# Will this change to a Trainium2 kernel pass its check?

The kernel runs 3 model parts in a row (ditxl, bertb, codegen350) on the 8 cores of one Trainium2 chip. It is written with Tile and Bass and kept as a source tree under src/, which a build step joins into one file. The check builds it, runs it in the instruction-level simulator with the race detector on, and compares the outputs with a reference. The source before the change passes.

## The change

~~~diff
--- a/src/ditxl/gates.py
+++ b/src/ditxl/gates.py
@@ -1,25 +1,19 @@
-from concourse import mybir
 from src.ditxl.config import CHUNK, MY_T
-ALU = mybir.AluOpType
 GATES = ((18, "dgate2"), (45, "dgate5"))
-def pool(c):
-    g, a, s = c.pool, c.a, c.s
-    g.wait_ge(s.m_dve, 6)
-    for f in range(6):
-        for i in range(3):
-            k = GATES[f // 3][0] + 3 * (f % 3) + i
-            t = g.tensor_scalar(a["dg_rep"][:, 3 * f + i, :], a["ones_b"][:, 0:MY_T], a["dmod"][:, k : k + 1], None, op0=ALU.mult)
-        t.then_inc(s.g_pool, 1)
+def dve(c):
+    c.dve.drain()
+    c.dve.tensor_copy(c.a["dmod_b"][:], c.a["dmod"][:]).then_inc(c.s.m_dve, 1)
 def pe(c, banks):
-    c.pe.wait_ge(c.s.const, 3)
+    c.pe.wait_ge(c.s.m_dve, 7)
     c.pe.wait_ge(c.s.v_dve, 4)
     for f in range(6):
-        c.pe.wait_ge(c.s.g_pool, f + 1)
         if f >= len(banks):
             c.pe.wait_ge(c.s.g_act, f + 1 - len(banks))
         ps = c.a.bank(banks[f % len(banks)])
         for i in range(3):
-            last = c.pe.matmul(ps[0:MY_T, 128 * i : 128 * i + 128], c.a["dg_rep"][:, 3 * f + i, :], c.a["id_b"][:], start=True, stop=True)
+            k = GATES[f // 3][0] + 3 * (f % 3) + i
+            column = c.a["dmod_b"][:, k : k + 1].to_broadcast([128, MY_T])
+            last = c.pe.matmul(ps[0:MY_T, 128 * i : 128 * i + 128], column, c.a["id_b"][:], start=True, stop=True)
         last.then_inc(c.s.g_pe, 1)
 def act(c, banks):
     for f in range(6):
--- a/src/ditxl/layer.py
+++ b/src/ditxl/layer.py
@@ -28,9 +28,7 @@
     mod.second_send(c)
     qkv.value_pool(c)
     attn.mix_send(c, 0)
-    gates.pool(c)
     attn.mix_send(c, 1)
-    proj.pool_residual(c)
     mlp.pad(c)
     proj.pool_rstd(c)
     proj.send(c)
@@ -43,7 +41,7 @@
     ln1.columns_pe(c)
     steps(c, ATTN_PE, {"Q": qkv.pair_pe, "V": qkv.value_pe, "S": attn.scores_pe, "T": attn.turn_pe, "M": mod.second_pe, "X": attn.mix_pe})
     warm(c, 8, c.a["dw_qkv"][:, 0, :, :].rearrange("p w e -> p (w e)"))
-    gates.pe(c, (6, 7))
+    gates.pe(c, (6, 7, 1))
     proj.pe(c)
     mlp.up_pe(c)
     steps(c, MLP, {"D": mlp.down_pe, "U": mlp.sum_pe})
@@ -53,7 +51,7 @@
         ln1.tile_act(c, n)
     ln1.columns_out(c, (2, 5, 8), True)
     steps(c, ATTN_ACT, {"Q": qkv.pair_out, "V": qkv.value_out, "E": attn.exp_act})
-    gates.act(c, (6, 7))
+    gates.act(c, (6, 7, 1))
     proj.act(c)
     preload(c, AF.Gelu_apprx_tanh)
     mlp.up_act(c)
@@ -72,6 +70,7 @@
     table = {"Q": qkv.pair_out, "S": attn.max_dve, "T": attn.turn_dve, "M": mod.second_dve, "X": attn.mix_dve}
     table["N"] = lambda c: mod.total(c, 18, 54, "dmod_all2", c.s.rx_mod2)
     steps(c, ATTN_DVE, table)
+    gates.dve(c)
     proj.dve(c)
     steps(c, MLP, {"D": lambda c, i: mlp.down_out(c, i, 0), "U": mlp.sum_dve})
 
--- a/src/ditxl/loads.py
+++ b/src/ditxl/loads.py
@@ -44,7 +44,7 @@
     pid = c.sp.partition_id()
     load("own1", a["dx_own"][0:48, :], x["ditxl_x"][bass.ds(pid * 48 + HALF, 48), :])
     load("own0", a["dx_own"][48:96, :], x["ditxl_x"][bass.ds(pid * 48, 48), :])
-    load("bo", a["dbo"][:], x["ditxl_b_o"][:].partition_broadcast(MY_T))
+    load("bo", a["dbo"][:], x["ditxl_b_o"][:].partition_broadcast(1))
     load("bd", a["dbd"][:], x["ditxl_b_down"][:].partition_broadcast(MY_T))
     issue_parts(c, AT, "w_up", 3, a["dw_up"][:], x["ditxl_w_up"][:, :].rearrange("(k p) c -> p k c", p=128))
     wd = x["ditxl_w_down"]
--- a/src/ditxl/plan.py
+++ b/src/ditxl/plan.py
@@ -10,15 +10,15 @@
         [("dqk", (72, 2, 2, T), BF), ("dv", (128, 6, 2, E + 1), BF), ("dpT", (128, 2, 6, T), BF), ("dp", (128, 4, T), BF)],
         [("dh2_all", (128, 8, KT * MY_T), BF), ("dhidT", (128, 5, T), BF), ("dsend", (128, 6, D), BF)],
     ],
-    "kt": [[("dg_rep", (128, 18, MY_T), BF), ("dgap", (128, 576), BF),
+    "kt": [[("dgap", (128, 2304), BF),
             ("dgate2", (MY_T, D), F32), ("dgate5", (MY_T, D), F32), ("dx1", (MY_T, D), F32)]],
     "act": [[
         ("dy", (MY_T, D), BF),
         ("dcond", (128, 2), BF), ("dtanh", (128, 2), F32), ("dsilu", (128, 2), BF),
-        ("dmod_part", (128, 54), F32), ("dmod_all", (128, 8, 18), F32), ("dmod_all2", (128, 8, 36), F32), ("dmod", (128, 54), F32),
+        ("dmod_part", (128, 54), F32), ("dmod_all", (128, 8, 18), F32), ("dmod_all2", (128, 8, 36), F32), ("dmod", (128, 54), F32), ("dmod_b", (128, 54), BF),
         ("dst", (128, 6, 18), F32), ("dmv", (128, 6, 2), F32), ("drstd", (128, 6), F32), ("dnb", (128, 6), F32), ("dbq", (72, 2), F32),
         ("dnmax", (128, 12), F32), ("drinv", (MY_T, 16), F32), ("dbv", (128, MY_E), BF),
-        ("dx_own", (MY_T, D), BF), ("dbo", (MY_T, D), BF), ("dbd", (MY_T, D), BF),
+        ("dx_own", (MY_T, D), BF), ("dbo", (1, D), BF), ("dbd", (MY_T, D), BF),
         ("dxn2", (MY_T, D), BF), ("dmix", (MY_T, 8, MY_E), BF), ("dmix_all", (MY_T, 8, MY_E), BF),
         ("dmixT", (128, KT * MY_T), BF), ("dh2T", (128, KT * MY_T), BF),
         ("dtmp", (MY_T, CHUNK), F32),
--- a/src/ditxl/proj.py
+++ b/src/ditxl/proj.py
@@ -21,14 +21,15 @@
     for i, ks in enumerate(HALVES):
         transposes(c.nc, turned(c, 4 + i, ks), [mix[:, 128 * k : 128 * k + 128] for k in ks], a["id_b"]).then_inc(s.p_pe, 1)
     c.pe.wait_ge(s.s_exp, 12)
-    for n in names("wo", 3):
+    for n in (*names("wo", 3), "bo"):
         c.pe.wait_ge(*landed(c, AT[n]))
     for n in range(3):
         for k in range(KT):
             if n == 0 and k in (0, 5):
                 c.pe.wait_ge(s.p_act if k else s.p_dve, 1)
-            last = c.pe.matmul(a.bank(1 + n)[0:MY_T, 0:CHUNK], a["dmixT"][:, tile(k)], a["dw_o"][:, k, at(n)], start=k == 0, stop=k == KT - 1)
-        last.then_inc(s.p_pe, 1)
+            c.pe.matmul(a.bank(1 + n)[0:MY_T, 0:CHUNK], a["dmixT"][:, tile(k)], a["dw_o"][:, k, at(n)], start=k == 0, stop=False)
+        bias = a["dbo"][:, at(n)]
+        c.pe.matmul(a.bank(1 + n)[0:MY_T, 0:CHUNK], a["ones_b"][0:1, 0:MY_T], bias, start=False, stop=True).then_inc(s.p_pe, 1)
     c.pe.wait_ge(s.g_act, 6)
     for n in range(3):
         c.pe.wait_ge(s.p_dve, 3 + n)
@@ -49,13 +50,6 @@
         else:
             last = c.dve.tensor_scalar(a["dh2T"][:, tile(k)], piece_bank(c, n)[:, tile(i)], gain, bias, op0=ALU.mult, op1=ALU.add)
     last.then_inc(c.s.p_act if n == 1 else c.s.p_dve, 1)
-def pool_residual(c):
-    c.pool.wait_ge(c.s.g_act, 3)
-    for n in ("bo", "own1", "own0"):
-        c.pool.wait_ge(*landed(c, AT[n]))
-    c.pool.tensor_tensor(c.a["dx1"][:], c.a["dgate2"][:], c.a["dbo"][:], ALU.mult)
-    c.pool.drain()
-    c.pool.tensor_tensor(c.a["dx1"][:], c.a["dx1"][:], c.a["dx_own"][:], ALU.add).then_inc(c.s.p_pool, 1)
 def pool_rstd(c):
     c.pool.wait_ge(c.s.p_dve, 2)
     norms.rstd(c, c.a["drstd"][0:MY_T, 0:1], c.a["dmv"][0:MY_T, 0, 1:2], EPS).then_inc(c.s.p_pool, 1)
@@ -63,18 +57,20 @@
     a, s, v = c.a, c.s, c.dve
     v.wait_ge(s.p_pe, 1)
     v.tensor_copy(a["dmixT"][:, 0 : 5 * MY_T], turned(c, 4, HALVES[0])).then_inc(s.p_dve, 1)
-    v.wait_ge(s.p_pool, 1)
+    v.wait_ge(s.g_act, 3)
+    for n in ("own1", "own0"):
+        v.wait_ge(*landed(c, AT[n]))
     st, mv = a["dst"][0:MY_T, 0, :], a["dmv"][0:MY_T, 0, :]
     for n in range(3):
         v.wait_ge(s.p_pe, 3 + n)
         v.tensor_tensor(a["dtmp"][:], a.bank(1 + n)[0:MY_T, 0:CHUNK], a["dgate2"][:, at(n)], ALU.mult)
         v.drain()
-        v.tensor_tensor(a["dx1"][:, at(n)], a["dtmp"][:], a["dx1"][:, at(n)], ALU.add)
+        v.tensor_tensor(a["dx1"][:, at(n)], a["dtmp"][:], a["dx_own"][:, at(n)], ALU.add)
         v.drain()
         v.bn_stats(st[:, 6 * n : 6 * n + 6], a["dx1"][:, at(n)])
     v.drain()
     v.bn_aggr(mv, st).then_inc(s.p_dve, 1)
-    v.wait_ge(s.p_pool, 2)
+    v.wait_ge(s.p_pool, 1)
     for n in range(3):
         norms.shift_scale(c.nc, a["dxn2"][:, at(n)], a["dx1"][:, at(n)], mv[:, 0:1], a["drstd"][0:MY_T, 0:1]).then_inc(s.p_dve, 1)
     piece_out(c, 0)
~~~

## Review

The change moves gate columns from the pool engine to a broadcast matmul operand, adds bank 1 to the gate banks, folds the output bias into the projection and resizes tiles. The question for layer.py is the order of steps on each engine, and what stands ahead of the gate and projection steps.

~~~text
$ cat -n src/ditxl/layer.py | sed -n '1,76p'
1	from src.common import consts
2	from concourse import mybir
3	from src.common.blocks import preload, warm
4	from src.common.order import steps
5	from src.bertb import loads as bertb
6	from src.ditxl import attn, gates, ln1, loads, mlp, mod, proj, qkv
7	AF = mybir.ActivationFunctionType
8	SENDS = 10
9	MLP = "D0 D1 D2 U0 U1 U2"
10	ATTN_PE = "Q0 Q1 S0 S1 Q2 T0 S2 Q3 T1 S3 T2 S4 M T3 S5 V0 T4 S6 V1 T5 S7 V2 T6 S8 V3 T7 S9 V4 T8 S10 V5 T9 S11 X0 T10 T11 X1"
11	ATTN_ACT = "Q0 E0 Q2 E1 E2 E3 E4 E5 V0 E6 V1 E7 V2 E8 V3 E9 V4 E10 V5 E11"
12	ATTN_DVE = "Q1 S0 S1 T0 S2 Q3 T1 S3 T2 S4 M T3 S5 T4 S6 T5 S7 T6 S8 T7 S9 T8 S10 T9 S11 X0 T10 T11 X1 N"
13	def run(c):
14	    loads.first(c)
15	    bertb.early(c)
16	    pool(c)
17	    pe(c)
18	    act(c)
19	    dve(c)
20	def pool(c):
21	    consts.make(c)
22	    qkv.ones(c)
23	    for n in range(2):
24	        ln1.tile_pool(c, n)
25	    mod.first_send(c)
26	    for n in range(2, 6):
27	        ln1.tile_pool(c, n)
28	    mod.second_send(c)
29	    qkv.value_pool(c)
30	    attn.mix_send(c, 0)
31	    gates.pool(c)
32	    attn.mix_send(c, 1)
33	    proj.pool_residual(c)
34	    mlp.pad(c)
35	    proj.pool_rstd(c)
36	    proj.send(c)
37	    mlp.residual(c)
38	    mlp.down_send(c)
39	    c.pool.wait_ge(c.s.tx, SENDS * c.pool.remote_dma_broadcast_local_sem_inc)
40	def pe(c):
41	    mod.first_pe(c)
42	    mod.pack_pe(c)
43	    ln1.columns_pe(c)
44	    steps(c, ATTN_PE, {"Q": qkv.pair_pe, "V": qkv.value_pe, "S": attn.scores_pe, "T": attn.turn_pe, "M": mod.second_pe, "X": attn.mix_pe})
45	    warm(c, 8, c.a["dw_qkv"][:, 0, :, :].rearrange("p w e -> p (w e)"))
46	    gates.pe(c, (6, 7))
47	    proj.pe(c)
48	    mlp.up_pe(c)
49	    steps(c, MLP, {"D": mlp.down_pe, "U": mlp.sum_pe})
50	def act(c):
51	    mod.silu_act(c)
52	    for n in range(6):
53	        ln1.tile_act(c, n)
54	    ln1.columns_out(c, (2, 5, 8), True)
55	    steps(c, ATTN_ACT, {"Q": qkv.pair_out, "V": qkv.value_out, "E": attn.exp_act})
56	    gates.act(c, (6, 7))
57	    proj.act(c)
58	    preload(c, AF.Gelu_apprx_tanh)
59	    mlp.up_act(c)
60	    for i in range(3):
61	        mlp.down_out(c, i, 1)
62	def dve(c):
63	    mod.silu_dve(c)
64	    for n in range(2):
65	        ln1.tile_dve(c, n)
66	    mod.first_dve(c)
67	    mod.pack_dve(c)
68	    for n in range(2, 6):
69	        ln1.tile_dve(c, n)
70	    mod.total(c, 0, 18, "dmod_all", c.s.rx_mod)
71	    ln1.columns_out(c, (0, 1, 3, 4, 6, 7), False)
72	    table = {"Q": qkv.pair_out, "S": attn.max_dve, "T": attn.turn_dve, "M": mod.second_dve, "X": attn.mix_dve}
73	    table["N"] = lambda c: mod.total(c, 18, 54, "dmod_all2", c.s.rx_mod2)
74	    steps(c, ATTN_DVE, table)
75	    proj.dve(c)
76	    steps(c, MLP, {"D": lambda c, i: mlp.down_out(c, i, 0), "U": mlp.sum_dve})
~~~

The layer.py lines show gates.pe then proj.pe on PE, gates.act then proj.act on ACT, and mlp.pad after attn.mix_send on POOL. The question is how proj.py orders banks and counters.

~~~text
$ cat -n src/ditxl/proj.py | sed -n '1,80p'
1	from concourse import mybir
2	from src.common import exchange, norms
3	from src.common.blocks import transposes
4	from src.common.stream import landed, names
5	from src.ditxl.config import CHUNK, EPS, KT, MY_T
6	from src.ditxl.loads import AT
7	ALU, AF = mybir.AluOpType, mybir.ActivationFunctionType
8	HALVES = (range(0, 5), range(5, KT))
9	PIECES = (6, 7, 4)
10	def at(n):
11	    return slice(CHUNK * n, CHUNK * n + CHUNK)
12	def tile(k):
13	    return slice(MY_T * k, MY_T * k + MY_T)
14	def turned(c, bank, ks):
15	    return c.a.bank16(bank)[:, 0 : MY_T * len(ks)]
16	def pe(c):
17	    a, s = c.a, c.s
18	    mix = a["dmix_all"][:].rearrange("p r f -> p (r f)")
19	    c.pe.wait_ge(s.rx_mix, 2 * exchange.PER_SEND)
20	    c.pe.wait_ge(s.t_ev, 12)
21	    for i, ks in enumerate(HALVES):
22	        transposes(c.nc, turned(c, 4 + i, ks), [mix[:, 128 * k : 128 * k + 128] for k in ks], a["id_b"]).then_inc(s.p_pe, 1)
23	    c.pe.wait_ge(s.s_exp, 12)
24	    for n in names("wo", 3):
25	        c.pe.wait_ge(*landed(c, AT[n]))
26	    for n in range(3):
27	        for k in range(KT):
28	            if n == 0 and k in (0, 5):
29	                c.pe.wait_ge(s.p_act if k else s.p_dve, 1)
30	            last = c.pe.matmul(a.bank(1 + n)[0:MY_T, 0:CHUNK], a["dmixT"][:, tile(k)], a["dw_o"][:, k, at(n)], start=k == 0, stop=k == KT - 1)
31	        last.then_inc(s.p_pe, 1)
32	    c.pe.wait_ge(s.g_act, 6)
33	    for n in range(3):
34	        c.pe.wait_ge(s.p_dve, 3 + n)
35	        ins = [a["dxn2"][:, 128 * k : 128 * k + 128] for k in range(3 * n, 3 * n + 3)]
36	        for i, t in enumerate(ins):
37	            last = transposes(c.nc, piece_bank(c, n)[:, tile(i)], [t], a["perm"])
38	        last.then_inc(s.p_pe, 1)
39	def piece_bank(c, n):
40	    return c.a.bank16(PIECES[n])[:, 0 : 3 * MY_T]
41	def piece_out(c, n):
42	    a = c.a
43	    (c.act if n == 1 else c.dve).wait_ge(c.s.p_pe, 6 + n)
44	    for i in range(3):
45	        k = 3 * n + i
46	        gain, bias = a["dmod"][:, 36 + k : 37 + k], a["dmod"][:, 27 + k : 28 + k]
47	        if n == 1:
48	            last = c.act.activation(a["dh2T"][:, tile(k)], piece_bank(c, n)[:, tile(i)], AF.Identity, bias=bias, scale=gain)
49	        else:
50	            last = c.dve.tensor_scalar(a["dh2T"][:, tile(k)], piece_bank(c, n)[:, tile(i)], gain, bias, op0=ALU.mult, op1=ALU.add)
51	    last.then_inc(c.s.p_act if n == 1 else c.s.p_dve, 1)
52	def pool_residual(c):
53	    c.pool.wait_ge(c.s.g_act, 3)
54	    for n in ("bo", "own1", "own0"):
55	        c.pool.wait_ge(*landed(c, AT[n]))
56	    c.pool.tensor_tensor(c.a["dx1"][:], c.a["dgate2"][:], c.a["dbo"][:], ALU.mult)
57	    c.pool.drain()
58	    c.pool.tensor_tensor(c.a["dx1"][:], c.a["dx1"][:], c.a["dx_own"][:], ALU.add).then_inc(c.s.p_pool, 1)
59	def pool_rstd(c):
60	    c.pool.wait_ge(c.s.p_dve, 2)
61	    norms.rstd(c, c.a["drstd"][0:MY_T, 0:1], c.a["dmv"][0:MY_T, 0, 1:2], EPS).then_inc(c.s.p_pool, 1)
62	def dve(c):
63	    a, s, v = c.a, c.s, c.dve
64	    v.wait_ge(s.p_pe, 1)
65	    v.tensor_copy(a["dmixT"][:, 0 : 5 * MY_T], turned(c, 4, HALVES[0])).then_inc(s.p_dve, 1)
66	    v.wait_ge(s.p_pool, 1)
67	    st, mv = a["dst"][0:MY_T, 0, :], a["dmv"][0:MY_T, 0, :]
68	    for n in range(3):
69	        v.wait_ge(s.p_pe, 3 + n)
70	        v.tensor_tensor(a["dtmp"][:], a.bank(1 + n)[0:MY_T, 0:CHUNK], a["dgate2"][:, at(n)], ALU.mult)
71	        v.drain()
72	        v.tensor_tensor(a["dx1"][:, at(n)], a["dtmp"][:], a["dx1"][:, at(n)], ALU.add)
73	        v.drain()
74	        v.bn_stats(st[:, 6 * n : 6 * n + 6], a["dx1"][:, at(n)])
75	    v.drain()
76	    v.bn_aggr(mv, st).then_inc(s.p_dve, 1)
77	    v.wait_ge(s.p_pool, 2)
78	    for n in range(3):
79	        norms.shift_scale(c.nc, a["dxn2"][:, at(n)], a["dx1"][:, at(n)], mv[:, 0:1], a["drstd"][0:MY_T, 0:1]).then_inc(s.p_dve, 1)
80	    piece_out(c, 0)
~~~

The question for gates.py is what the ACT half of the gates reads, writes and increments, and under which waits.

~~~text
$ cat -n src/ditxl/gates.py | sed -n '1,28p'
1	from concourse import mybir
2	from src.ditxl.config import CHUNK, MY_T
3	ALU = mybir.AluOpType
4	GATES = ((18, "dgate2"), (45, "dgate5"))
5	def pool(c):
6	    g, a, s = c.pool, c.a, c.s
7	    g.wait_ge(s.m_dve, 6)
8	    for f in range(6):
9	        for i in range(3):
10	            k = GATES[f // 3][0] + 3 * (f % 3) + i
11	            t = g.tensor_scalar(a["dg_rep"][:, 3 * f + i, :], a["ones_b"][:, 0:MY_T], a["dmod"][:, k : k + 1], None, op0=ALU.mult)
12	        t.then_inc(s.g_pool, 1)
13	def pe(c, banks):
14	    c.pe.wait_ge(c.s.const, 3)
15	    c.pe.wait_ge(c.s.v_dve, 4)
16	    for f in range(6):
17	        c.pe.wait_ge(c.s.g_pool, f + 1)
18	        if f >= len(banks):
19	            c.pe.wait_ge(c.s.g_act, f + 1 - len(banks))
20	        ps = c.a.bank(banks[f % len(banks)])
21	        for i in range(3):
22	            last = c.pe.matmul(ps[0:MY_T, 128 * i : 128 * i + 128], c.a["dg_rep"][:, 3 * f + i, :], c.a["id_b"][:], start=True, stop=True)
23	        last.then_inc(c.s.g_pe, 1)
24	def act(c, banks):
25	    for f in range(6):
26	        c.act.wait_ge(c.s.g_pe, f + 1)
27	        out = c.a[GATES[f // 3][1]][:, CHUNK * (f % 3) : CHUNK * (f % 3) + CHUNK]
28	        c.act.copy(out, c.a.bank(banks[f % len(banks)])[0:MY_T, 0:CHUNK]).then_inc(c.s.g_act, 1)
~~~

The proj.py and gates.py lines set the counters p_dve, p_act, p_pool and g_act. The counter m_dve is waited for at 6 in the old gates and at 7 in the new. The question for mod.py is how m_dve is counted up and when dmod is complete.

~~~text
$ cat -n src/ditxl/mod.py | sed -n '1,73p'
1	from concourse import mybir
2	from src.common import exchange
3	from src.common.blocks import transposes
4	from src.common.stream import landed
5	from src.bertb.config import COL_Q as BERT_Q, SCALE as BERT_SCALE
6	from src.ditxl.config import COL_MOD, COL_Q, SCALE
7	from src.ditxl.loads import AT, ROWS
8	ALU, AF, X = mybir.AluOpType, mybir.ActivationFunctionType, mybir.AxisListType
9	PARTS = ((slice(0, 128), slice(0, 1)), (slice(0, 16), slice(1, 2)))
10	def silu_act(c):
11	    c.act.wait_ge(*landed(c, AT["cond"]))
12	    c.act.wait_ge(*landed(c, AT["cond16"]))
13	    for p, i in PARTS:
14	        c.act.activation(c.a["dtanh"][p, i], c.a["dcond"][p, i], AF.Tanh, scale=0.5).then_inc(c.s.m_act, 1)
15	def silu_dve(c):
16	    c.dve.wait_ge(c.s.m_act, 2)
17	    for p, i in PARTS:
18	        t = c.a["dtanh"][p, i]
19	        c.dve.tensor_scalar(t, t, 1.0, 0.5, op0=ALU.add, op1=ALU.mult)
20	    c.dve.drain()
21	    for p, i in PARTS:
22	        last = c.dve.tensor_tensor(c.a["dsilu"][p, i], c.a["dtanh"][p, i], c.a["dcond"][p, i], ALU.mult)
23	    last.then_inc(c.s.m_dve, 1)
24	def part(c, lo, hi, bank):
25	    ps, a = c.a.bank(bank), c.a
26	    for w, (p, i) in zip(("dw_mod", "dw_mod16"), PARTS):
27	        for m in range(lo, hi):
28	            first, end = i.start == 0 and m == lo, i.start == 1
29	            last = c.pe.matmul(ps[:, m : m + 1], a[w][:, 128 * m : 128 * m + 128], a["dsilu"][p, i], start=first, stop=end, skip_group_check=True)
30	    last.then_inc(c.s.m_pe, 1)
31	def first_pe(c):
32	    c.pe.wait_ge(c.s.m_dve, 1)
33	    c.pe.wait_ge(*landed(c, AT["mod"]))
34	    c.pe.wait_ge(*landed(c, AT["mod16"]))
35	    part(c, 0, 18, 0)
36	def pack_pe(c):
37	    for n in ROWS:
38	        c.pe.wait_ge(*landed(c, AT[n]))
39	    c.pe.wait_ge(c.s.const, 2)
40	    transposes(c.nc, c.a.bank16(1)[:, 0:152], [c.a["rows"][:], c.a["rows2"][:]], c.a["id_b"]).then_inc(c.s.m_pe, 1)
41	def first_dve(c):
42	    c.dve.wait_ge(c.s.m_pe, 1)
43	    c.dve.tensor_copy(c.a["dmod_part"][:, 0:18], c.a.bank(0)[:, 0:18]).then_inc(c.s.m_dve, 1)
44	def first_send(c):
45	    c.pool.wait_ge(c.s.m_dve, 2)
46	    exchange.gather(c, c.a["dmod_all"][:], c.a["dmod_part"][:, 0:18], c.s.rx_mod)
47	def pack_dve(c):
48	    cols = c.a["cols"]
49	    c.dve.wait_ge(c.s.m_pe, 2)
50	    c.dve.tensor_copy(cols[:], c.a.bank16(1)[:, 0:128])
51	    c.dve.tensor_copy(c.a["cols2"][:], c.a.bank16(1)[:, 128:152])
52	    c.dve.drain()
53	    c.dve.tensor_scalar(cols[:, BERT_Q : BERT_Q + 6], cols[:, BERT_Q : BERT_Q + 6], BERT_SCALE, None, op0=ALU.mult)
54	    for at in (COL_MOD + 9, COL_MOD + 36):
55	        c.dve.tensor_scalar(cols[:, at : at + 9], cols[:, at : at + 9], 1.0, None, op0=ALU.add)
56	    c.dve.tensor_scalar(c.a["dbq"][:], cols[0:72, COL_Q : COL_Q + 2], SCALE, None, op0=ALU.mult).then_inc(c.s.m_dve, 1)
57	def total(c, lo, hi, name, rx):
58	    a, v = c.a, c.dve
59	    v.wait_ge(rx, exchange.PER_SEND)
60	    v.tensor_reduce(a["dmod"][:, lo:hi], a[name][:].rearrange("p r m -> p m r"), X.X, ALU.add)
61	    v.drain()
62	    v.tensor_tensor(a["dmod"][:, lo:hi], a["dmod"][:, lo:hi], a["cols"][:, COL_MOD + lo : COL_MOD + hi], ALU.add).then_inc(c.s.m_dve, 1)
63	def second_pe(c):
64	    c.pe.wait_ge(*landed(c, AT["mod_b"]))
65	    c.pe.wait_ge(*landed(c, AT["mod16_b"]))
66	    c.pe.wait_ge(c.s.q_dve, 4)
67	    part(c, 18, 54, 7)
68	def second_dve(c):
69	    c.dve.wait_ge(c.s.m_pe, 3)
70	    c.dve.tensor_copy(c.a["dmod_part"][:, 18:54], c.a.bank(7)[:, 18:54]).then_inc(c.s.m_dve, 1)
71	def second_send(c):
72	    c.pool.wait_ge(c.s.m_dve, 5)
73	    exchange.gather(c, c.a["dmod_all2"][:], c.a["dmod_part"][:, 18:54], c.s.rx_mod2)
~~~

mod.py lines 23, 43, 56, 62 and 70 give m_dve counts 1 to 6. New hazards: gate strip 5 in bank 1 against the projection start in bank 1, attention's last reader of bank 1, removal of const 3. The question for attn.py is who uses bank 1.

~~~text
$ cat -n src/ditxl/attn.py | sed -n '1,65p'
1	from concourse import mybir
2	from src.common import exchange, softmax
3	from src.common.blocks import transposes
4	from src.ditxl.config import CHUNK, E, MY_T
5	ALU = mybir.AluOpType
6	def two_banks(c, n):
7	    return c.a.bank(2 * (n % 2), 2).rearrange("p (c s) -> p c s", c=2)[:, :, 0:CHUNK]
8	def scores_pe(c, n):
9	    h, t = divmod(n, 6)
10	    if t == 0:
11	        c.pe.wait_ge(c.s.q_act, 2 + 2 * h)
12	        c.pe.wait_ge(c.s.q_dve, 2 + 2 * h)
13	    if n >= 2:
14	        c.pe.wait_ge(c.s.s_exp, n - 1)
15	    for i in (0, 1):
16	        q, k = c.a["dqk"][:, 0, h, 128 * t : 128 * t + 128], c.a["dqk"][:, 1, h, CHUNK * i : CHUNK * i + CHUNK]
17	        last = c.pe.matmul(two_banks(c, n)[:, i, :], q, k, start=True, stop=True)
18	    last.then_inc(c.s.s_pe, 1)
19	def max_dve(c, n):
20	    c.dve.wait_ge(c.s.s_pe, n + 1)
21	    softmax.minus_max(c.nc, c.a["dnmax"][:, n : n + 1], two_banks(c, n)).then_inc(c.s.s_max, 1)
22	def exp_act(c, n):
23	    c.act.wait_ge(c.s.s_max, n + 1)
24	    if n >= 4:
25	        c.act.wait_ge(c.s.t_pe, n - 3)
26	    out = c.a["dp"][:, n % 4, :].rearrange("p (c s) -> p c s", c=2)
27	    softmax.exp(c.nc, out, two_banks(c, n), c.a["dnmax"][:, n : n + 1]).then_inc(c.s.s_exp, 1)
28	def turn_pe(c, n):
29	    c.pe.wait_ge(c.s.s_exp, n + 1)
30	    if n >= 2:
31	        c.pe.wait_ge(c.s.t_ev, n - 1)
32	    p = c.a["dp"][:, n % 4, :]
33	    transposes(c.nc, c.a.bank16(4 + n % 2)[:, 0:768], [p[:, 128 * s : 128 * s + 128] for s in range(6)], c.a["id_b"]).then_inc(c.s.t_pe, 1)
34	def turn_dve(c, n):
35	    h, t = divmod(n, 6)
36	    c.dve.wait_ge(c.s.t_pe, n + 1)
37	    src = c.a.bank16(4 + n % 2)[:, 0:768].rearrange("p (s t) -> p s t", s=6)
38	    c.dve.tensor_copy(c.a["dpT"][:, h, :, 128 * t : 128 * t + 128], src).then_inc(c.s.t_ev, 1)
39	def mix_bank(c, half):
40	    return c.a.bank(6 + half)[0:MY_T, 0 : 4 * (E + 1)].rearrange("p (j e) -> p j e", j=4)
41	def mix_pe(c, h):
42	    c.pe.wait_ge(c.s.t_ev, 6 * h + 6)
43	    c.pe.wait_ge(c.s.q_pool, 7)
44	    for half in (0, 1):
45	        if h == 1:
46	            c.pe.wait_ge(c.s.v_dve, half + 1)
47	        for j in range(4):
48	            at = MY_T * (4 * half + j)
49	            m = min(128, 768 - at)
50	            for s in range(6):
51	                out = c.a.bank(6 + half)[0:m, (E + 1) * j : (E + 1) * (j + 1)]
52	                last = c.pe.matmul(out, c.a["dpT"][:, h, s, at : at + m], c.a["dv"][:, s, h, :], start=s == 0, stop=s == 5)
53	        last.then_inc(c.s.v_pe, 1)
54	def mix_dve(c, h):
55	    for half in (0, 1):
56	        c.dve.wait_ge(c.s.v_pe, 2 * h + half + 1)
57	        ps, r = mix_bank(c, half), c.a["drinv"][:, 8 * h + 4 * half : 8 * h + 4 * half + 4]
58	        c.dve.reciprocal(r, ps[:, :, E])
59	        c.dve.drain()
60	        out = c.a["dmix"][:, 4 * half : 4 * half + 4, E * h : E * h + E]
61	        c.dve.tensor_tensor(out, ps[:, :, 0:E], r.unsqueeze(2).to_broadcast([MY_T, 4, E]), ALU.mult).then_inc(c.s.v_dve, 1)
62	def mix_send(c, h):
63	    c.pool.wait_ge(c.s.v_dve, 2 * h + 2)
64	    at = slice(E * h, E * h + E)
65	    exchange.all_to_all(c, c.a["dmix_all"][:, :, at], c.a["dmix"][:, :, at], c.s.rx_mix)
~~~

attn.py line 7 puts scores in banks 0 to 3. The hazard of const 3 also depends on the query, key and value steps. The question for qkv.py is which banks these use, and where ones are written.

~~~text
$ cat -n src/ditxl/qkv.py | sed -n '1,56p'
1	from concourse import mybir
2	from src.common.stream import landed
3	from src.ditxl.config import CHUNK, COL_K, E, KT, MY_E, SCALE
4	from src.ditxl.loads import AT
5	ALU, AF = mybir.AluOpType, mybir.ActivationFunctionType
6	PAIRS = (6, 4, 6, 6)
7	def ones(c):
8	    c.pool.memset(c.a["dv"][:, :, :, E : E + 1], 1.0).then_inc(c.s.q_pool, 1)
9	def pair_pe(c, n):
10	    h, which = divmod(n, 2)
11	    if n == 0:
12	        c.pe.wait_ge(c.s.l_evd, 6)
13	        c.pe.wait_ge(c.s.l_eva, 3)
14	    if n < 2:
15	        c.pe.wait_ge(*landed(c, AT["wk" if which else "wq"]))
16	    else:
17	        c.pe.wait_ge(c.s.q_act, 2 * n - 2)
18	    for k in range(KT):
19	        for i in (0, 1):
20	            ps = c.a.bank(PAIRS[n] + i)[0:E, 0:CHUNK]
21	            w = c.a["dw_qkv"][:, k, which, E * h : E * h + E]
22	            last = c.pe.matmul(ps, w, c.a["dhT"][:, k, CHUNK * i : CHUNK * i + CHUNK], start=k == 0, stop=k == KT - 1)
23	    last.then_inc(c.s.q_pe, 1)
24	def pair_out(c, n):
25	    h, which = divmod(n, 2)
26	    (c.dve if which else c.act).wait_ge(c.s.q_pe, n + 1)
27	    if which == 0:
28	        c.act.wait_ge(c.s.m_dve, 3)
29	    for i in (0, 1):
30	        ps, out = c.a.bank(PAIRS[n] + i)[0:E, 0:CHUNK], c.a["dqk"][:, which, h, CHUNK * i : CHUNK * i + CHUNK]
31	        if which:
32	            c.dve.tensor_scalar(out, ps, c.a["cols"][0:E, COL_K + h : COL_K + h + 1], None, op0=ALU.add).then_inc(c.s.q_dve, 1)
33	        else:
34	            c.act.activation(out, ps, AF.Identity, bias=c.a["dbq"][:, h : h + 1], scale=SCALE).then_inc(c.s.q_act, 1)
35	def value_pe(c, t):
36	    if t == 0:
37	        c.pe.wait_ge(*landed(c, AT["wv"]))
38	    if t == 0:
39	        c.pe.wait_ge(c.s.q_dve, 4)
40	    elif t == 1:
41	        c.pe.wait_ge(c.s.m_dve, 5)
42	    else:
43	        c.pe.wait_ge(c.s.q_act, 3 + t)
44	    ps = c.a.bank(6 + t % 2)[:, 0:MY_E]
45	    for k in range(KT):
46	        last = c.pe.matmul(ps, c.a["dhT"][:, k, 128 * t : 128 * t + 128], c.a["dw_qkv"][:, k, 2, :], start=k == 0, stop=k == KT - 1)
47	    last.then_inc(c.s.q_pe, 1)
48	def value_out(c, t):
49	    c.act.wait_ge(c.s.q_pe, 5 + t)
50	    c.act.copy(c.a["dv"][:, t, :, 0:E], c.a.bank(6 + t % 2)[:, 0:MY_E].rearrange("p (h e) -> p h e", h=2)).then_inc(c.s.q_act, 1)
51	def value_pool(c):
52	    c.pool.wait_ge(*landed(c, AT["bv"]))
53	    for t in range(6):
54	        c.pool.wait_ge(c.s.q_act, 5 + t)
55	        v = c.a["dv"][:, t, :, 0:E]
56	        c.pool.tensor_tensor(v, v, c.a["dbv"][:].rearrange("p (h e) -> p h e", h=2), ALU.add).then_inc(c.s.q_pool, 1)
~~~

The const semaphore was waited at 3 in the old gates.pe and at 2 in mod.pack_pe. The question for consts.py is which tile each increment of const completes, in particular id_b and ones_b.

~~~text
$ cat -n src/common/consts.py | sed -n '1,31p'
1	from concourse import mybir
2	from src.common.arena import BF, F32
3	ALU = mybir.AluOpType
4	PLAN = {
5	    "const": [[
6	        ("id_b", (128, 128), BF), ("id_f", (128, 128), F32), ("perm", (128, 96), BF), ("ones_b", (128, 128), BF),
7	        ("rows", (128, 128), BF),
8	        ("cols", (128, 128), F32),
9	        ("mask24", (48, 24), F32), ("hsel", (48, 128), F32), ("ones_f", (128, 1), F32), ("mhalf", (128, 2), F32), ("junk", (128, 2), F32),
10	        ("shift", (48, 96), BF), ("rows2", (24, 128), BF), ("cols2", (128, 24), F32),
11	    ]],
12	}
13	def where(g, t, pattern, base, step, op=ALU.is_equal):
14	    return g.affine_select(t, t, pattern=pattern, compare_op=op, fill=0.0, base=base, channel_multiplier=step)
15	def make(c):
16	    g, a = c.pool, c.a
17	    g.memset(a["rows"][:], 0.0).then_inc(c.s.const, 1)
18	    g.memset(a["mhalf"][:], -0.5)
19	    g.memset(a["id_b"][:], 1.0)
20	    g.drain()
21	    where(g, a["id_b"][:], [[-1, 128]], 0, 1).then_inc(c.s.const, 1)
22	    for t in ("perm", "ones_b", "id_f", "ones_f", "shift", "hsel"):
23	        g.memset(a[t][:], 1.0)
24	    g.drain()
25	    where(g, a["id_f"][:], [[-1, 128]], 0, 1)
26	    where(g, a["perm"][:].rearrange("p (c n) -> p c n", c=6), [[-1, 6], [-6, 16]], 0, 1)
27	    where(g, a["shift"][:], [[-1, 96]], 48, 1)
28	    where(g, a["hsel"][:, 0:64], [[0, 64]], 23, -1, ALU.is_ge)
29	    where(g, a["hsel"][:, 64:128], [[0, 64]], -24, 1, ALU.is_ge)
30	    g.drain()
31	    g.tensor_tensor(a["mask24"][:], a["id_f"][0:48, 0:24], a["id_f"][0:48, 24:48], ALU.add).then_inc(c.s.const, 1)
~~~

consts.py increments const three times. proj.py was read through line 80 and its ACT part lay beyond. The question for lines 80 to 91 is what proj.act waits for and when it increments p_act relative to gates.act.

~~~text
$ cat -n src/ditxl/proj.py | sed -n '80,91p'
80	    piece_out(c, 0)
81	    piece_out(c, 2)
82	def act(c):
83	    a, s = c.a, c.s
84	    c.act.wait_ge(s.p_pe, 2)
85	    c.act.copy(a["dmixT"][:, 5 * MY_T :], turned(c, 5, HALVES[1])).then_inc(s.p_act, 1)
86	    piece_out(c, 1)
87	def send(c):
88	    for n, (sem, count, rx) in enumerate(((c.s.p_dve, 6, c.s.rx_h2a), (c.s.p_act, 2, c.s.rx_h2b), (c.s.p_dve, 7, c.s.rx_h2c))):
89	        c.pool.wait_ge(sem, count)
90	        at = slice(3 * MY_T * n, 3 * MY_T * n + 3 * MY_T)
91	        exchange.gather(c, c.a["dh2_all"][:, :, at], c.a["dh2T"][:, at], rx)
~~~

The proj.py order of waits has line 29 as a key point for bank 1. The question for exchange.py is what increments rx_mix, and whether any ACT progress stands behind it.

~~~text
$ cat -n src/common/exchange.py | sed -n '1,10p'
1	PER_SEND = 16
2	PER_SHARED = 32
3	def send(c, out, src, rx, **how):
4	    return c.pool.remote_dma_broadcast_einops(out, src, rx, c.s.tx, **how)
5	def gather(c, out, src, rx):
6	    return send(c, out, src, rx, repeat="R p f -> S p R f")
7	def all_to_all(c, out, src, rx):
8	    return send(c, out, src, rx, rearrange="R p S f -> S p R f")
9	def gather_rows(c, out, src, rx):
10	    return send(c, out, src, rx, repeat="R p f -> S (R p) f")
~~~

exchange.py shows POOL sends. Loads reach proj.pe through landed. The question for stream.py is which engine issues the loads and what count landed returns.

~~~text
$ cat -n src/common/stream.py | sed -n '1,14p'
1	def landed(c, i):
2	    return c.ring[i % len(c.ring)], 16 * (i // len(c.ring) + 1)
3	def issue(c, i, out, src):
4	    r = len(c.ring)
5	    if i >= r:
6	        c.sp.wait_ge(c.ring[i % r], 16 * (i // r))
7	    c.sp.dma_start(out=out, in_=src).then_inc(c.ring[i % r], 16)
8	def names(name, n):
9	    return [f"{name}.{i}" for i in range(n)]
10	def issue_parts(c, at, name, n, out, src):
11	    step = out.shape[1] // n
12	    for i, part in enumerate(names(name, n)):
13	        cols = slice(step * i, step * i + step)
14	        issue(c, at[part], out[:, cols], src[:, cols])
~~~

SP issues loads. No ordering edge between ACT's last gate copy and PE's first projection write was found in the lines read. What does the check report for bank 1?

## Verdict

1. The change cycles gate strips through banks 6, 7, 1, feeds PE from dmod_b, and moves the bias into the projection.
2. dmod_b: m_dve counts 1, 2, 3, 4, 5, 6 at mod.py 23, 43, 56, 62, 70, 62; gates.dve, after a drain, makes 7. Closed.
3. Strip 2 enters bank 1 after attention: DVE stands past S10 at count 7; turn_pe (attn.py 29) has waited for s_exp 12. Closed.
4. const 3: mix_pe waits for q_pool 7, whose increments follow consts.make and its drains on POOL. Closed.
5. p_pool now counts 1 at pool_rstd, matching its wait. Closed.
6. Strip 5 lies in bank 1 (5 % 3 = 2). ACT reads it at gates.py 28. proj.pe writes bank 1 at n=0, k=0 with start. Before that PE has waited for g_act 3, rx_mix, t_ev 12, s_exp 12, loads and p_dve 1. ACT's exps precede the gate copies; p_dve 1 is DVE's copy after p_pe 1; SP issues loads; POOL sends the mix. None carries g_act 6. p_act 1 comes at k=5, g_act 6 at proj.py 32: both too late. Before, strip 5 was in bank 7, guarded by line 32.
7. Open: zero-step stationary operand.
8. Point 6 weighs most: unordered ACT read and PE write.

Forecast: data race.

## The check

~~~text
tile_stack_ditxl_bertb_codegen350.py: 37 modules, 1638 lines
E   concourse.bass_interp.WorkerRaceCondition: Worker process crashed during simulation: 2 (exit code 1), 3 (exit code 1), 4 (exit code 1), 5 (exit code 1), 6 (exit code 1), 7 (exit code 1), 8 (exit code 1)
E   Worker 2 raised bass_rust.PsumBankConflict: PSUM bank conflict (core 1): PE WRITE(psum) and the earlier Activation READ(psum) both use PSUM bank 1, partitions 0-31, and nothing orders them: the earlier instruction is Activation instruction #42 and engine PE is only synchronized with Activation instructions through #39. Two engines may not access one 2048-byte PSUM bank within the same 32-partition quadrant at the same time, reads included and whether or not their bytes overlap (here partitions 0-95 on Activation and 0-95 on PE): the bank is one single-ported RAM per partition and the hardware does not arbitrate. On trn2 the NEFF runs to completion and NRT reports TRAINIUM_NC_ERROR_TYPE_PSUM_COLLISION (NRT_EXEC_COMPLETED_WITH_ERR, code 1004), a colliding read can return corrupted data and a colliding Activation or DVE write is mostly dropped; measured for every pairing of a PE write, an Activation read or write and a DVE read or write in one block, clean across quadrants and across banks. Order the two with a semaphore wait, or put them on different banks. (neuron-cc's scheduler f
E   Prior Instruction I-1352 : ACT TensorCopy wait:S[k_g_pe]>=6 out=[dt.float32@timed_kernel/dgate5_324_set+768:[[1152, 96], [1, 384]]] in=[dt.float32@psum_set+512:[[4096, 96], [1, 384]]]  update:S[k_g_act]++1 layer=timed_kernel
E   Current Instruction I-959 :  PE Matmult wait:S[k_p_dve]>=1 out=[dt.float32@psum_set+512:[[4096, 96], [1, 384]]] in=[dt.bfloat16@timed_kernel/dw_o_139_set:[[10368, 128], [1, 384]], dt.bfloat16@timed_kernel/dmixT_958_set:[[864, 128], [1, 96]]] start_tensor_calc=True stop_tensor_calc=False tile_size=(128, 128) tile_position=(0, 0)  layer=timed_kernel
E   Prior READ AP: PhysicalAccessPattern(ap=[[4096, 96], [1, 384]], offset=512, dtype=dt.float32, dynamic_ap_info=None, memref='psum', memsetref='psum_set', shape_register=None, bass_ap=None)
E   Current WRITE AP: PhysicalAccessPattern(ap=[[4096, 96], [1, 384]], offset=512, dtype=dt.float32, dynamic_ap_info=None, memref='psum', memsetref='psum_set', shape_register=None, bass_ap=None)
E   Prior Instruction Traceback:
E     File "test_sim_stack_ditxl_bertb_codegen350.py", line 1161, in test_tile_stack_ditxl_bertb_codegen350
E       _rtest()
E     File "test_sim_stack_ditxl_bertb_codegen350.py", line 867, in test_tile_stack_ditxl_bertb_codegen350
E       _ret = tile_stack_ditxl_bertb_codegen350_kernel(tc, ins, outs)
E     File "src/main.py:7, in tile_stack_ditxl_bertb_codegen350_kernel
E       schedule__program(tc, ins, outs)
E     File "src/schedule.py:16, in schedule__program
E       ditxl_layer__run(c)
E     File "src/ditxl/layer.py:18, in ditxl_layer__run
E       ditxl_layer__act(c)
E     File "src/ditxl/layer.py:54, in ditxl_layer__act
E       ditxl_gates__act(c, (6, 7, 1))
E     File "src/ditxl/gates.py:22, in ditxl_gates__act
E       c.act.copy(out, c.a.bank(banks[f % len(banks)])[0:ditxl_config__MY_T, 0:ditxl_config__CHUNK]).then_inc(c.s.g_act, 1)
E   Current Instruction Traceback:
E     File "test_sim_stack_ditxl_bertb_codegen350.py", line 1161, in test_tile_stack_ditxl_bertb_codegen350
E       _rtest()
E     File "test_sim_stack_ditxl_bertb_codegen350.py", line 867, in test_tile_stack_ditxl_bertb_codegen350
E       _ret = tile_stack_ditxl_bertb_codegen350_kernel(tc, ins, outs)
E     File "src/main.py:7, in tile_stack_ditxl_bertb_codegen350_kernel
E       schedule__program(tc, ins, outs)
E     File "src/schedule.py:16, in schedule__program
E       ditxl_layer__run(c)
E     File "src/ditxl/layer.py:17, in ditxl_layer__run
E       ditxl_layer__pe(c)
E     File "src/ditxl/layer.py:45, in ditxl_layer__pe
E       ditxl_proj__pe(c)
E     File "src/ditxl/proj.py:30, in ditxl_proj__pe
E       c.pe.matmul(a.bank(1 + n)[0:ditxl_config__MY_T, 0:ditxl_config__CHUNK], a["dmixT"][:, ditxl_proj__tile(k)], a["dw_o"][:, k, ditxl_proj__at(n)], start=k == 0, stop=False)
E   (The other workers' errors are in this exception's `raised`, and on stderr.)
1 failed
~~~

## Finding the cause

The check names ACT's gate copy and PE's first projection matmul in bank 1, without an order. A bank that no engine takes up between gates.act and mlp.up_pe would cure it. The question is which lines of ditxl address PSUM banks.

~~~text
$ grep -rnE 'bank|warm\(' src/ditxl
src/ditxl/gates.py:6:def pe(c, banks):
src/ditxl/gates.py:10:        if f >= len(banks):
src/ditxl/gates.py:11:            c.pe.wait_ge(c.s.g_act, f + 1 - len(banks))
src/ditxl/gates.py:12:        ps = c.a.bank(banks[f % len(banks)])
src/ditxl/gates.py:18:def act(c, banks):
src/ditxl/gates.py:22:        c.act.copy(out, c.a.bank(banks[f % len(banks)])[0:MY_T, 0:CHUNK]).then_inc(c.s.g_act, 1)
src/ditxl/proj.py:14:def turned(c, bank, ks):
src/ditxl/proj.py:15:    return c.a.bank16(bank)[:, 0 : MY_T * len(ks)]
src/ditxl/proj.py:30:            c.pe.matmul(a.bank(1 + n)[0:MY_T, 0:CHUNK], a["dmixT"][:, tile(k)], a["dw_o"][:, k, at(n)], start=k == 0, stop=False)
src/ditxl/proj.py:32:        c.pe.matmul(a.bank(1 + n)[0:MY_T, 0:CHUNK], a["ones_b"][0:1, 0:MY_T], bias, start=False, stop=True).then_inc(s.p_pe, 1)
src/ditxl/proj.py:38:            last = transposes(c.nc, piece_bank(c, n)[:, tile(i)], [t], a["perm"])
src/ditxl/proj.py:40:def piece_bank(c, n):
src/ditxl/proj.py:41:    return c.a.bank16(PIECES[n])[:, 0 : 3 * MY_T]
src/ditxl/proj.py:49:            last = c.act.activation(a["dh2T"][:, tile(k)], piece_bank(c, n)[:, tile(i)], AF.Identity, bias=bias, scale=gain)
src/ditxl/proj.py:51:            last = c.dve.tensor_scalar(a["dh2T"][:, tile(k)], piece_bank(c, n)[:, tile(i)], gain, bias, op0=ALU.mult, op1=ALU.add)
src/ditxl/proj.py:66:        v.tensor_tensor(a["dtmp"][:], a.bank(1 + n)[0:MY_T, 0:CHUNK], a["dgate2"][:, at(n)], ALU.mult)
src/ditxl/layer.py:43:    warm(c, 8, c.a["dw_qkv"][:, 0, :, :].rearrange("p w e -> p (w e)"))
src/ditxl/mlp.py:19:        return c.pe.matmul(c.a.bank(n % 8)[0 : HT[m], 0:CHUNK], w, h2[:, 4 * half : 4 * half + 4, k, :], start=k == 0, stop=k == KT - 1)
src/ditxl/mlp.py:24:    warm(c, 20, c.a["dw_up"][:, 0, 0:512])
src/ditxl/mlp.py:41:        ps = c.a.bank(n % 8)[0 : HT[m], 0:CHUNK].rearrange("p (r c t) -> p r c t", r=4, c=6)
src/ditxl/mlp.py:56:            last = c.pe.matmul(c.a.bank(DOWN[q % 6])[:, 0:CHUNK], hid, c.a["dw_down"][:, m, at(ORDER[i])], start=m == 0, stop=m == 4)
src/ditxl/mlp.py:61:        out, ps = c.a["dsend"][:, q % 6, at(ORDER[i])], c.a.bank(DOWN[q % 6])[:, 0:CHUNK]
src/ditxl/mlp.py:86:        last = c.pe.matmul(c.a.bank(SUM[i])[0:MY_T, 0:CHUNK], c.a["id_b"][0:MY_T, 0:MY_T], c.a["drecv"][:, r, at(ORDER[i])], start=r == 0, stop=r == 7)
src/ditxl/mlp.py:93:    c.dve.tensor_tensor(c.a["dtmp"][:], c.a.bank(SUM[i])[0:MY_T, 0:CHUNK], c.a["dgate5"][:, cols], ALU.mult)
src/ditxl/attn.py:6:def two_banks(c, n):
src/ditxl/attn.py:7:    return c.a.bank(2 * (n % 2), 2).rearrange("p (c s) -> p c s", c=2)[:, :, 0:CHUNK]
src/ditxl/attn.py:17:        last = c.pe.matmul(two_banks(c, n)[:, i, :], q, k, start=True, stop=True)
src/ditxl/attn.py:21:    softmax.minus_max(c.nc, c.a["dnmax"][:, n : n + 1], two_banks(c, n)).then_inc(c.s.s_max, 1)
src/ditxl/attn.py:27:    softmax.exp(c.nc, out, two_banks(c, n), c.a["dnmax"][:, n : n + 1]).then_inc(c.s.s_exp, 1)
src/ditxl/attn.py:33:    transposes(c.nc, c.a.bank16(4 + n % 2)[:, 0:768], [p[:, 128 * s : 128 * s + 128] for s in range(6)], c.a["id_b"]).then_inc(c.s.t_pe, 1)
src/ditxl/attn.py:37:    src = c.a.bank16(4 + n % 2)[:, 0:768].rearrange("p (s t) -> p s t", s=6)
src/ditxl/attn.py:39:def mix_bank(c, half):
src/ditxl/attn.py:40:    return c.a.bank(6 + half)[0:MY_T, 0 : 4 * (E + 1)].rearrange("p (j e) -> p j e", j=4)
src/ditxl/attn.py:51:                out = c.a.bank(6 + half)[0:m, (E + 1) * j : (E + 1) * (j + 1)]
src/ditxl/attn.py:57:        ps, r = mix_bank(c, half), c.a["drinv"][:, 8 * h + 4 * half : 8 * h + 4 * half + 4]
src/ditxl/mod.py:24:def part(c, lo, hi, bank):
src/ditxl/mod.py:25:    ps, a = c.a.bank(bank), c.a
src/ditxl/mod.py:40:    transposes(c.nc, c.a.bank16(1)[:, 0:152], [c.a["rows"][:], c.a["rows2"][:]], c.a["id_b"]).then_inc(c.s.m_pe, 1)
src/ditxl/mod.py:43:    c.dve.tensor_copy(c.a["dmod_part"][:, 0:18], c.a.bank(0)[:, 0:18]).then_inc(c.s.m_dve, 1)
src/ditxl/mod.py:50:    c.dve.tensor_copy(cols[:], c.a.bank16(1)[:, 0:128])
(48 lines in all)
~~~

The question for layer.py is how the changed kernel writes the bank lists for PE and ACT.

~~~text
$ cat -n src/ditxl/layer.py | sed -n '36,60p'
36	    mlp.down_send(c)
37	    c.pool.wait_ge(c.s.tx, SENDS * c.pool.remote_dma_broadcast_local_sem_inc)
38	def pe(c):
39	    mod.first_pe(c)
40	    mod.pack_pe(c)
41	    ln1.columns_pe(c)
42	    steps(c, ATTN_PE, {"Q": qkv.pair_pe, "V": qkv.value_pe, "S": attn.scores_pe, "T": attn.turn_pe, "M": mod.second_pe, "X": attn.mix_pe})
43	    warm(c, 8, c.a["dw_qkv"][:, 0, :, :].rearrange("p w e -> p (w e)"))
44	    gates.pe(c, (6, 7, 1))
45	    proj.pe(c)
46	    mlp.up_pe(c)
47	    steps(c, MLP, {"D": mlp.down_pe, "U": mlp.sum_pe})
48	def act(c):
49	    mod.silu_act(c)
50	    for n in range(6):
51	        ln1.tile_act(c, n)
52	    ln1.columns_out(c, (2, 5, 8), True)
53	    steps(c, ATTN_ACT, {"Q": qkv.pair_out, "V": qkv.value_out, "E": attn.exp_act})
54	    gates.act(c, (6, 7, 1))
55	    proj.act(c)
56	    preload(c, AF.Gelu_apprx_tanh)
57	    mlp.up_act(c)
58	    for i in range(3):
59	        mlp.down_out(c, i, 1)
60	def dve(c):
~~~

The results show the bank lists at layer.py lines 44 and 54; between them and mlp.up_pe the printed PSUM lines put the projection in banks 1 to 3, its turns in 4 and 5, its pieces in 6, 7, 4. Bank 0 returns at mlp.py lines 19 and 24. Does the kernel pass with bank 0 as third gate bank?

The message names a PSUM bank conflict in bank 1: the ACT copy of dgate5 columns (gates.py 22) and the first PE projection matmul (proj.py 30) are unordered. The changed layer.py lines 44 and 54 give gates the banks (6, 7, 1), so strip 5 lies in bank 1. For strip 5 gates.pe waits for g_act 3, which covers strips 0 to 2. proj.pe then writes bank 1 at n=0, k=0 after p_dve 1, an increment by DVE that does not carry g_act 6. Its g_act 6 wait follows the projection, and p_act 1 is waited for at k=5. In bank 0 the next PE write is in mlp.up_pe, behind p_act 2, which ACT increments after gates.act.

~~~diff
--- a/src/ditxl/layer.py
+++ b/src/ditxl/layer.py
@@ -41,7 +41,7 @@
     ln1.columns_pe(c)
     steps(c, ATTN_PE, {"Q": qkv.pair_pe, "V": qkv.value_pe, "S": attn.scores_pe, "T": attn.turn_pe, "M": mod.second_pe, "X": attn.mix_pe})
     warm(c, 8, c.a["dw_qkv"][:, 0, :, :].rearrange("p w e -> p (w e)"))
-    gates.pe(c, (6, 7, 1))
+    gates.pe(c, (6, 7, 0))
     proj.pe(c)
     mlp.up_pe(c)
     steps(c, MLP, {"D": mlp.down_pe, "U": mlp.sum_pe})
@@ -51,7 +51,7 @@
         ln1.tile_act(c, n)
     ln1.columns_out(c, (2, 5, 8), True)
     steps(c, ATTN_ACT, {"Q": qkv.pair_out, "V": qkv.value_out, "E": attn.exp_act})
-    gates.act(c, (6, 7, 1))
+    gates.act(c, (6, 7, 0))
     proj.act(c)
     preload(c, AF.Gelu_apprx_tanh)
     mlp.up_act(c)
~~~

The bank conflict likely goes away and the kernel likely passes: three gate banks remain, and bank 0 is not written again before p_act 2 and g_act 6. The moved act tiles beside bertb are the remaining risk, since the section boundary was not read.

~~~text
tile_stack_ditxl_bertb_codegen350.py: 37 modules, 1638 lines
Relative error of output 0 in the simulator: 2.482e-03
Relative error of output 1 in the simulator: 4.500e-03
Relative error of output 2 in the simulator: 6.049e-03
1 passed
~~~

The fix was run again with one part left out at a time (lines of the changed kernel):
- src/ditxl/layer.py:44: needed; without it: E   AssertionError: relative error 2.014485e-01 > 2e-2 in output 0
- src/ditxl/layer.py:54: needed; without it: E   concourse.bass_interp.WorkerRaceCondition: Worker process crashed during simulation: 1 (exit code 1), 2 (exit code 1), 3 (exit code 1), 4 (exit code 1), 5 (exit code 1), 6 (exit code 1), 7 (exit c

## Why

The change gives gates.pe and gates.act in src/ditxl/layer.py the banks (6, 7, 1), which puts strip 5, the last part of dgate5, in PSUM bank 1. For that strip PE waits for g_act 3, which covers strips 0 to 2. In src/ditxl/proj.py the first projection matmul then writes bank 1 after p_dve 1, an increment made by DVE, while the wait for g_act 6 stands behind the projection. The check reported a PsumBankConflict between this PE write and ACT's copy of strip 5. With bank 0 in both lists and nothing else altered, the kernel passed; leaving out either edit failed. Where PE and ACT had the same bank list, the kernel passed when PE's next write to strip 5's bank came after its g_act 6 wait, and failed when it came before.

Read before the verdict: src/ditxl/layer.py:1-76, src/ditxl/proj.py:1-80, src/ditxl/gates.py:1-28, src/ditxl/mod.py:1-73, src/ditxl/attn.py:1-65, src/ditxl/qkv.py:1-56, src/common/consts.py:1-31, src/ditxl/proj.py:80-91, src/common/exchange.py:1-10, src/common/stream.py:1-14.
